# Will this change to a Trainium2 kernel pass its check?

The kernel runs 3 model parts in a row (sana, mpt1b, qwenmoe) on the 8 cores of one Trainium2 chip. It is written with Tile and Bass and kept as a source tree under src/, which a build step joins into one file. The check builds it, runs it in the instruction-level simulator with the race detector on, and compares the outputs with a reference. The source before the change passes.

## The change

~~~diff
--- /dev/null
+++ b/src/common/acts.py
@@ -0,0 +1,5 @@
+LOG_EXP = "natural_log_exp_and_others"
+GELU = "gelu_apprx_tanh_and_others"
+def use(k, tables):
+    k.nc.scalar.preload_act_table_set(tables)
+
--- a/src/qwenmoe/project.py
+++ b/src/qwenmoe/project.py
@@ -1,3 +1,4 @@
+from src.common.exchange import arrival
 from src.common.kit import ACT, ALU, BF, P
 from src.common.norm import inverse_root
 from src.common.pe import chain, flip
@@ -11,10 +12,12 @@
     for name in ("cos", "sin"):
         source = i["qwenmoe_" + name][:, :].to_broadcast([TOKENS, 64])
         nc.scalar.dma_start(out=b["q." + name][:], in_=source).then_inc(k.sem("q.angles"), 16)
+    nc.sync.wait_ge(k.sem("red_v"), 2)
     nc.sync.dma_start(out=b["q.res"][:], in_=b["m.ys"][1:ROWS:2, 0, :]).then_inc(k.sem("q.res"), 16)
 def norm(k):
     nc, b, a = k.nc, k.buf, k.sem("rms_a")
     rows = b["m.y1"][0:ROWS, 0].rearrange("p r c -> p (r c)")
+    nc.scalar.wait_ge(arrival(k, "y1", 0), 16)
     nc.scalar.activation(b["q.z"][:], rows, ACT.Square, accum_out=b["q.ss"][:]).then_inc(a, 1)
     nc.scalar.wait_ge(a, 1)
     inverse_root(nc, b["q.root"][:], b["q.ln"][:], b["q.ss"][:], b["eps"][0:ROWS, EPS : EPS + 1], a, 1, scale=1.0 / DIM)
--- a/src/sana/project.py
+++ b/src/sana/project.py
@@ -3,19 +3,20 @@
 from src.common.kit import ACT, BF, P
 from src.common.pe import chain, flip
 from src.common.stream import filled
-from src.sana.config import B_K, B_Q, B_V, BROW_PARTS, F_QUERY, GROUPS, HEAD_COLS, KV, QUERY
+from src.sana.config import B_K, B_O, B_Q, B_V, BROW_PARTS, COLS, F_QUERY, GROUPS, HEAD_COLS, KV, QUERY
 from src.sana.ln_in import NORM
 from src.sana.plan import HEAD_PARTS
-def load_rows(k, head0):
-    i, row = k.ins, k.buf["brow"]
-    at = 0
+def load_head_rows(k, head0):
+    row, at = k.buf["brow"], 0
     for name in ("sana_b_q", "sana_b_k", "sana_b_v"):
-        source = i[name][bass.ds(head0, HEAD_COLS)].unsqueeze(0)
-        k.nc.scalar.dma_start(out=row[0:1, at : at + HEAD_COLS], in_=source).then_inc(k.sem("brow"), 16)
+        source = k.ins[name][bass.ds(head0, HEAD_COLS)].unsqueeze(0)
+        k.nc.sync.dma_start(out=row[0:1, at : at + HEAD_COLS], in_=source).then_inc(k.sem("brow"), 16)
         at += HEAD_COLS
+def load_column_rows(k):
+    row, at = k.buf["brow"], B_O
     for name in ("sana_b_o", "sana_b_mup", "sana_b_mdown"):
-        k.nc.scalar.dma_start(out=row[0:1, at : at + 280], in_=i[name][:].unsqueeze(0)).then_inc(k.sem("brow"), 16)
-        at += 280
+        k.nc.scalar.dma_start(out=row[0:1, at : at + COLS], in_=k.ins[name][:].unsqueeze(0)).then_inc(k.sem("brow"), 16)
+        at += COLS
 def _pairs(k, t, weight, bias):
     h, w, b = k.buf["h"], k.buf[weight], k.buf
     pairs = [(h[:, t, c, :], w[:, c, :]) for c in range(17)]
--- a/src/schedule.py
+++ b/src/schedule.py
@@ -1,5 +1,5 @@
 from contextlib import ExitStack
-from src.common import consts, exchange, stream
+from src.common import acts, consts, exchange, stream
 from src.common.arena import open_arena, place
 from src.common.kit import Kit, P
 from src.mpt1b import alibi, attend, qkv
@@ -31,18 +31,15 @@
         place(k, m_plan.BUFFERS)
         place(k, q_plan.EARLY_BUFFERS)
         core = k.nc.sync.partition_id()
-        first = plan.loads(k, plan.first_column(k.nc.sync, core))
+        head0 = plan.first_column(k.nc.sync, core)
+        first = plan.loads(k, head0)
         m_first, m_ups = m_plan.loads(k)
         m_downs = m_plan.down_loads(k, (mpt.QKV[2], mpt.QKV[2], mpt.QKV[2] + 1, mpt.OUT[2]))
         q_early, q_loads = q_plan.early_loads(k), q_plan.loads(k)
         stream.place_loads(k, [*first, *m_first, *q_early, *m_ups, *m_downs])
         rows = [t[:] for t in (*k.buf.values(), *k.bank)]
-        place(k, m_plan.MLP_BUFFERS)
-        stream.place_loads(k, q_loads)
-        kept = ["m.h2T", "m.x1", *m_plan.MLP_BUFFERS, *(load[0] for load in (*m_ups, *m_downs, *q_loads))]
-        mlp = [t[:] for t in (*map(k.buf.get, kept), *k.bank[0:4])]
         with tc.tile_critical(name="rows", done={(k.sem("done.rows"), 1): rows}):
-            sana_loads(k, first, core)
+            sana_loads(k, first, core, head0)
             stream.issue(k, [*m_first, *q_early, *m_ups])
             sana(k)
             mpt_attention(k, core)
@@ -50,44 +47,55 @@
             k.nc.gpsimd.nop().then_inc(k.sem("done.rows"), 1)
         for t in range(4):
             k.nc.sync.dma_start(out=outs[0][t * P : (t + 1) * P, :], in_=k.buf["y0"][:, t].rearrange("p r c -> p (r c)"))
+        place(k, m_plan.MLP_BUFFERS)
+        place(k, q_plan.BUFFERS)
+        stream.place_loads(k, q_loads)
+        q_used = [*q_plan.BUFFERS, *(load[0] for load in (*q_early, *q_loads))]
+        kept = ["m.h2T", "m.x1", *m_plan.MLP_BUFFERS, *(load[0] for load in (*m_ups, *m_downs)), "ident", "ones", "cols", "eps", "q.delta", *q_used]
+        late = {n for n in q_used if n in ("q.mx", "q.mixO", "q.mixT", "q.ys", "q.y2", "q.pm")}
+        mlp = [t[:] for t in (*(k.buf[n] for n in kept if n not in late), *k.bank[0:6])]
         with tc.tile_critical(name="mlp", done={(k.sem("done.mlp"), 1): mlp}):
             stream.issue(k, q_loads)
             mpt_mlp(k)
             k.nc.gpsimd.nop().then_inc(k.sem("done.mlp"), 1)
         for t in range(3):
             k.nc.sync.dma_start(out=outs[1][t * P : (t + 1) * P, :], in_=k.buf["m.y1"][:, t].rearrange("p r c -> p (r c)"))
-        place(k, q_plan.BUFFERS)
-        kept = ["ident", "ones", "cols", "eps", "q.delta", "m.y1", "m.ys", *q_plan.BUFFERS, *(load[0] for load in (*q_early, *q_loads))]
-        decode = [t[:] for t in (*map(k.buf.get, kept), *k.bank[0:7])]
+        kept = ["ident", "q.delta", "q.pb", "q.pn", "q.v", "q.res", "q.V0", "q.V1", "q.wo", *late]
+        decode = [t[:] for t in (*map(k.buf.get, kept), *(k.bank[n] for n in (1, 2, 4, 6)))]
         with tc.tile_critical(name="decode", done={(k.sem("done.decode"), 1): decode}):
             qwen(k)
             k.nc.gpsimd.nop().then_inc(k.sem("done.decode"), 1)
         k.nc.sync.dma_start(out=outs[2][:, :], in_=k.buf["q.y2"][:].rearrange("t r c -> t (r c)"))
-def sana_loads(k, loads, core):
+def sana_loads(k, loads, core, head0):
     exchange.open_doors(k)
-    consts.load(k)
-    for t in range(4):
-        ln_in.load(k, t)
-        if t < 2:
-            stream.issue(k, loads[t : t + 1])
+    ln_in.load(k, 0)
+    project.load_head_rows(k, head0)
+    stream.issue(k, loads[0:1])
+    ln_in.load(k, 1)
+    stream.issue(k, loads[1:2])
+    ln_in.load(k, 2)
+    ln_in.load(k, 3)
     stream.issue(k, loads[2:3])
     out.load(k, core)
     stream.issue(k, loads[3:6])
-    project.load_rows(k, plan.first_column(k.nc.scalar, k.nc.scalar.partition_id()))
+    consts.load(k)
+    project.load_column_rows(k)
     alibi.load(k)
     keys.load(k)
 def sana(k):
+    acts.use(k, acts.LOG_EXP)
     state.clear(k)
     ln_mid.clear(k)
     up.clear(k)
-    consts.turn_vectors(k)
     ln_in.measure(k, 0)
     ln_in.normalize(k, 0)
     ln_in.measure(k, 1)
+    consts.turn_vectors(k)
+    ln_in.turn(k, 0)
     for t in range(4):
-        ln_in.turn(k, t)
         if t < 3:
             ln_in.normalize(k, t + 1)
+            ln_in.turn(k, t + 1)
         if t < 2:
             ln_in.measure(k, t + 2)
         project.keys_values(k, t)
@@ -118,11 +126,13 @@
     for t in range(1, 4):
         ln_mid.normalize(k, t)
         ln_mid.turn(k, t)
+    acts.use(k, acts.GELU)
     for t in range(4):
         up.step(k, t)
         if t:
             up.turn(k, t - 1)
     up.turn(k, 3)
+    acts.use(k, acts.LOG_EXP)
     for i in range(4):
         down.step(k, i)
 def mpt_attention(k, core):
@@ -130,11 +140,12 @@
         m_ln_in.keep_residual(k, i, core)
     m_ln_in.measure(k, 0)
     m_ln_in.normalize(k, 0)
+    m_ln_in.turn(k, 0)
     for i in range(3):
-        m_ln_in.turn(k, i)
         if i < 2:
             m_ln_in.measure(k, i + 1)
             m_ln_in.normalize(k, i + 1)
+            m_ln_in.turn(k, i + 1)
         qkv.step(k, i)
         if i:
             attend.score(k, i - 1)
@@ -159,24 +170,26 @@
         k.nc.gpsimd.wait_ge(exchange.arrival(k, "y0", t), 16)
     k.nc.gpsimd.wait_ge(k.sem("sent"), 16 * (SANA_SENDS + MPT_SENDS))
 def mpt_mlp(k):
+    acts.use(k, acts.GELU)
     for j in range(8):
         m_up.step(k, j)
-    for i in range(2):
-        m_down.step(k, i)
+    acts.use(k, acts.LOG_EXP)
+    q_project.load(k)
+    m_down.step(k, 0)
+    m_down.step(k, 1)
     m_down.reduce(k, 0)
     m_down.step(k, 2)
+    q_project.norm(k)
     m_down.reduce(k, 1)
+    q_project.project(k)
     m_down.reduce(k, 2)
+    q_project.rotate(k)
+    q_attend.score(k)
+    q_attend.soften(k)
     for i in range(3):
         k.nc.gpsimd.wait_ge(exchange.arrival(k, "y1", i), 16)
     k.nc.gpsimd.wait_ge(k.sem("sent"), 16 * (SANA_SENDS + MPT_SENDS + TAIL_SENDS))
 def qwen(k):
-    q_project.load(k)
-    q_project.norm(k)
-    q_project.project(k)
-    q_project.rotate(k)
-    q_attend.score(k)
-    q_attend.soften(k)
     q_attend.mix(k)
     q_attend.send(k)
     q_out.step(k)
~~~

## Review

The diff reorders loads in sana_loads and moves consts.turn_vectors after ln_in.measure for tiles 0 and 1 in src/schedule.py. What does consts.py load, on which queue, and what does turn_vectors wait for?

~~~text
$ cat -n src/common/consts.py | sed -n '1,70p'
1	import numpy as np
2	from src.common.arena import SIDE
3	from src.common.kit import BF, F32, P
4	from src.common.pe import flip
5	VECTORS = (
6	    ("sana_g_a", 0, 2240), ("sana_b_a", 18, 2240), ("sana_g_m", 36, 280), ("sana_b_m", 39, 280),
7	    ("mpt1b_g_a", 42, 2048), ("mpt1b_g_m", 58, 256), ("qwenmoe_g_a", 60, 2048),
8	)
9	ROWS = 76
10	VECTOR_PARTS = 11
11	BUFFERS = {
12	    "ident": ("keep", 0, (P, P), BF),
13	    "ones": ("keep", 256, (P, P), BF),
14	    "cols": ("keep", 512, (P, 80), F32),
15	    "eps": ("keep", 832, (P, 2), F32),
16	    "vecs": ("keep", 864, (ROWS, P), BF),
17	    "smask": ("keep", 1120, (P, 132), BF),
18	}
19	EPS = (1e-5, 1e-6)
20	def tables(k):
21	    heads = np.arange(P) // 32
22	    same = heads[:, None] == heads[None, :]
23	    mask = np.concatenate([same, heads[:, None] == np.arange(4)[None, :]], axis=1)
24	    k.table["eye"] = k.nc.inline_tensor(np.eye(P, dtype=np.float32), name="eye")
25	    k.table["smask"] = k.nc.inline_tensor(mask.astype(np.float32), name="smask")
26	def load(k):
27	    nc, b = k.nc, k.buf
28	    nc.gpsimd.dma_start(out=b["ident"][:], in_=k.table["eye"][:, :]).then_inc(k.sem("ident"), 16)
29	    nc.gpsimd.dma_start(out=b["smask"][:], in_=k.table["smask"][:, :]).then_inc(k.sem("smask"), 16)
30	    nc.vector.memset(b["vecs"][:], 0.0).then_inc(k.sem("const"), 1)
31	    nc.vector.memset(b["ones"][:], 1.0).then_inc(k.sem("const"), 1)
32	    for i, e in enumerate(EPS):
33	        last = nc.vector.memset(b["eps"][:, i : i + 1], e)
34	    last.then_inc(k.sem("const"), 1)
35	    nc.scalar.wait_ge(k.sem("const"), 1)
36	    for name, row, length in VECTORS:
37	        whole, source = length // P, k.ins[name]
38	        parts = [(b["vecs"][row : row + whole, :], source[0 : whole * P].rearrange("(k p) -> k p", p=P))]
39	        if length % P:
40	            parts.append((b["vecs"][row + whole : row + whole + 1, 0 : length % P], source[whole * P : length].unsqueeze(0)))
41	        for out, in_ in parts:
42	            nc.scalar.dma_start(out=out, in_=in_).then_inc(k.sem("vecs"), 16)
43	def turn_vectors(k):
44	    nc, b = k.nc, k.buf
45	    nc.tensor.wait_ge(k.sem("ident"), 16)
46	    nc.tensor.wait_ge(k.sem("vecs"), 16 * VECTOR_PARTS)
47	    bank = k.bank[SIDE][:].bitcast(BF)
48	    flip(nc, bank, [b["vecs"][:, :]], b["ident"]).then_inc(k.full[SIDE], 1)
49	    nc.vector.wait_ge(k.full[SIDE], 1)
50	    nc.vector.tensor_copy(b["cols"][:, 0:ROWS], bank[:, 0:ROWS]).then_inc(k.free[SIDE], 1)
~~~

consts.py lines 44-50 show turn_vectors flips vecs into bank SIDE, raises full[SIDE] and free[SIDE] by 1, and writes cols on the vector engine. In the old src/schedule.py, what stands around the first hunks?

~~~text
$ cat -n src/schedule.py | sed -n '1,80p'
1	from contextlib import ExitStack
2	from src.common import consts, exchange, stream
3	from src.common.arena import open_arena, place
4	from src.common.kit import Kit, P
5	from src.mpt1b import alibi, attend, qkv
6	from src.mpt1b import config as mpt
7	from src.mpt1b import down as m_down
8	from src.mpt1b import ln_in as m_ln_in
9	from src.mpt1b import ln_mid as m_ln_mid
10	from src.mpt1b import out as m_out
11	from src.mpt1b import plan as m_plan
12	from src.mpt1b import up as m_up
13	from src.qwenmoe import attend as q_attend
14	from src.qwenmoe import keys
15	from src.qwenmoe import out as q_out
16	from src.qwenmoe import plan as q_plan
17	from src.qwenmoe import project as q_project
18	from src.sana import down, ln_in, ln_mid, mix, out, plan, project, state, up
19	SANA_SENDS = 1 + 4 * 8
20	MPT_SENDS = 3 * 3
21	TAIL_SENDS = 3 * 2 + 1
22	def run(tc, ins, outs):
23	    with ExitStack() as stack:
24	        k = Kit(tc, ins, outs)
25	        open_arena(stack, k)
26	        consts.tables(k)
27	        alibi.table(k)
28	        keys.table(k)
29	        place(k, consts.BUFFERS)
30	        place(k, plan.BUFFERS)
31	        place(k, m_plan.BUFFERS)
32	        place(k, q_plan.EARLY_BUFFERS)
33	        core = k.nc.sync.partition_id()
34	        first = plan.loads(k, plan.first_column(k.nc.sync, core))
35	        m_first, m_ups = m_plan.loads(k)
36	        m_downs = m_plan.down_loads(k, (mpt.QKV[2], mpt.QKV[2], mpt.QKV[2] + 1, mpt.OUT[2]))
37	        q_early, q_loads = q_plan.early_loads(k), q_plan.loads(k)
38	        stream.place_loads(k, [*first, *m_first, *q_early, *m_ups, *m_downs])
39	        rows = [t[:] for t in (*k.buf.values(), *k.bank)]
40	        place(k, m_plan.MLP_BUFFERS)
41	        stream.place_loads(k, q_loads)
42	        kept = ["m.h2T", "m.x1", *m_plan.MLP_BUFFERS, *(load[0] for load in (*m_ups, *m_downs, *q_loads))]
43	        mlp = [t[:] for t in (*map(k.buf.get, kept), *k.bank[0:4])]
44	        with tc.tile_critical(name="rows", done={(k.sem("done.rows"), 1): rows}):
45	            sana_loads(k, first, core)
46	            stream.issue(k, [*m_first, *q_early, *m_ups])
47	            sana(k)
48	            mpt_attention(k, core)
49	            stream.issue(k, m_downs)
50	            k.nc.gpsimd.nop().then_inc(k.sem("done.rows"), 1)
51	        for t in range(4):
52	            k.nc.sync.dma_start(out=outs[0][t * P : (t + 1) * P, :], in_=k.buf["y0"][:, t].rearrange("p r c -> p (r c)"))
53	        with tc.tile_critical(name="mlp", done={(k.sem("done.mlp"), 1): mlp}):
54	            stream.issue(k, q_loads)
55	            mpt_mlp(k)
56	            k.nc.gpsimd.nop().then_inc(k.sem("done.mlp"), 1)
57	        for t in range(3):
58	            k.nc.sync.dma_start(out=outs[1][t * P : (t + 1) * P, :], in_=k.buf["m.y1"][:, t].rearrange("p r c -> p (r c)"))
59	        place(k, q_plan.BUFFERS)
60	        kept = ["ident", "ones", "cols", "eps", "q.delta", "m.y1", "m.ys", *q_plan.BUFFERS, *(load[0] for load in (*q_early, *q_loads))]
61	        decode = [t[:] for t in (*map(k.buf.get, kept), *k.bank[0:7])]
62	        with tc.tile_critical(name="decode", done={(k.sem("done.decode"), 1): decode}):
63	            qwen(k)
64	            k.nc.gpsimd.nop().then_inc(k.sem("done.decode"), 1)
65	        k.nc.sync.dma_start(out=outs[2][:, :], in_=k.buf["q.y2"][:].rearrange("t r c -> t (r c)"))
66	def sana_loads(k, loads, core):
67	    exchange.open_doors(k)
68	    consts.load(k)
69	    for t in range(4):
70	        ln_in.load(k, t)
71	        if t < 2:
72	            stream.issue(k, loads[t : t + 1])
73	    stream.issue(k, loads[2:3])
74	    out.load(k, core)
75	    stream.issue(k, loads[3:6])
76	    project.load_rows(k, plan.first_column(k.nc.scalar, k.nc.scalar.partition_id()))
77	    alibi.load(k)
78	    keys.load(k)
79	def sana(k):
80	    state.clear(k)
~~~

consts.py lines 46-50 show that turn_vectors uses full[SIDE], free[SIDE] and cols. The diff moves that call and also the turns. Which lines of src/ touch SIDE, the brow, const and ident semaphores, or define measure, normalize, turn and clear?

~~~text
$ grep -rnE 'SIDE\]|"brow"|"const"|sem\("ident|def (measure|normalize|turn|clear)|"cols"' src
src/mpt1b/ln_mid.py:7:def normalize(k, i):
src/mpt1b/ln_mid.py:9:def turn(k, i):
src/mpt1b/ln_in.py:12:def measure(k, i):
src/mpt1b/ln_in.py:15:def normalize(k, i):
src/mpt1b/ln_in.py:20:def turn(k, i):
src/mpt1b/attend.py:9:    nc.tensor.wait_ge(k.free[SIDE], TURN + i + 1)
src/mpt1b/qkv.py:23:        nc.scalar.wait_ge(k.full[SIDE], TURN + i - 1)
src/mpt1b/qkv.py:29:def turn(k, i):
src/mpt1b/qkv.py:33:    nc.tensor.wait_ge(k.free[SIDE], TURN + i)
src/mpt1b/qkv.py:34:    bank = k.bank[SIDE][:].bitcast(BF)
src/mpt1b/qkv.py:35:    flip(nc, bank, [b["m.qk"][:, i % 2, P * g : P * (g + 1)] for g in range(4)], b["ident"]).then_inc(k.full[SIDE], 1)
src/mpt1b/qkv.py:36:    nc.vector.wait_ge(k.full[SIDE], TURN + i + 1)
src/mpt1b/qkv.py:38:    nc.vector.tensor_copy(out, bank[:, 0:512].rearrange("p (g f) -> p g f", g=4)).then_inc(k.free[SIDE], 1)
src/qwenmoe/project.py:29:    gain = b["cols"][:, G_A : G_A + CHUNKS].unsqueeze(2).to_broadcast([P, CHUNKS, ROWS])
src/qwenmoe/keys.py:11:def turn(k, g):
src/sana/mix.py:9:        nc.tensor.wait_ge(k.free[SIDE], STATE + 1)
src/sana/mix.py:29:def turn(k, t):
src/sana/ln_mid.py:5:def clear(k):
src/sana/ln_mid.py:9:def normalize(k, t):
src/sana/ln_mid.py:11:def turn(k, t):
src/sana/project.py:10:    i, row = k.ins, k.buf["brow"]
src/sana/project.py:14:        k.nc.scalar.dma_start(out=row[0:1, at : at + HEAD_COLS], in_=source).then_inc(k.sem("brow"), 16)
src/sana/project.py:17:        k.nc.scalar.dma_start(out=row[0:1, at : at + 280], in_=i[name][:].unsqueeze(0)).then_inc(k.sem("brow"), 16)
src/sana/project.py:23:    pairs.append((b["ones"][0:1, :], b["brow"][0:1, bias : bias + HEAD_COLS]))
src/sana/project.py:29:        nc.tensor.wait_ge(k.sem("brow"), 16 * BROW_PARTS)
src/sana/project.py:30:        nc.tensor.wait_ge(k.sem("const"), 2)
src/sana/project.py:58:def turn_query(k, t):
src/sana/state.py:4:def clear(k):
src/sana/state.py:7:    nc, b, bank = k.nc, k.buf, k.bank[SIDE]
src/sana/state.py:10:    nc.tensor.wait_ge(k.free[SIDE], STATE)
src/sana/state.py:17:    last.then_inc(k.full[SIDE], 1)
src/sana/state.py:19:    nc.vector.wait_ge(k.full[SIDE], STATE + 1)
src/sana/state.py:24:    last.then_inc(k.free[SIDE], 1)
src/sana/plan.py:16:    "brow": ("keep", 1408, (1, BROW), BF),
src/sana/ln_in.py:8:def measure(k, t):
src/sana/ln_in.py:11:def normalize(k, t):
src/sana/ln_in.py:13:def turn(k, t):
src/sana/dense.py:17:    pairs.append((b["ones"][0:1, :], b["brow"][0:1, bias : bias + COLS]))
src/sana/up.py:7:def clear(k):
src/sana/up.py:19:def turn(k, t):
(63 lines in all)
~~~

The grep shows state.py, ln_in.py, qkv.py and attend.py on bank SIDE or the row norm, with brow waited at project.py line 29 and const at line 30. Open: whether ln_in.measure and normalize wait for eps, written at consts.py lines 32-34. What do sana/ln_in.py lines 8-14 call and wait for?

~~~text
$ cat -n src/sana/ln_in.py | sed -n '1,30p'
1	from src.common import ln_rows
2	from src.common.kit import P
3	from src.sana.config import B_A, DIM, G_A, LN_IN
4	NORM = ln_rows.RowNorm("ln", 448, 0, LN_IN, (range(0, 6), range(6, 12), range(12, 18)), DIM, G_A, B_A)
5	def load(k, t):
6	    rows = k.ins["sana_x"][t * P : (t + 1) * P, :]
7	    k.nc.sync.dma_start(out=k.buf["x"][:, t, :], in_=rows).then_inc(k.sem(f"x{t}"), 16)
8	def measure(k, t):
9	    k.nc.vector.wait_ge(k.sem(f"x{t}"), 16)
10	    ln_rows.measure(k, NORM, t, k.buf["x"][:, t, :])
11	def normalize(k, t):
12	    ln_rows.normalize(k, NORM, t, k.buf["x"][:, t, :], k.buf["x"][:, t, :])
13	def turn(k, t):
14	    ln_rows.turn(k, NORM, t, k.buf["x"][:, t, :], k.buf["h"][:, t])
~~~

The lines of consts.py show eps and cols written by the vector engine, cols at line 50, and the ln_in files define measure, normalize and turn. How does the common row norm order its reads of eps, its read of cols and its vector, scalar and tensor semaphores?

~~~text
$ cat -n src/common/ln_rows.py | sed -n '1,60p'
1	from dataclasses import dataclass
2	from src.common.kit import ACT, ALU, BF, P
3	from src.common.norm import inverse_root, stats
4	from src.common.pe import flip
5	@dataclass(frozen=True)
6	class RowNorm:
7	    tag: str
8	    piece: int
9	    eps: int
10	    first: int
11	    groups: tuple
12	    width: int
13	    gain: int
14	    bias: int | None
15	def measure(k, s, i, rows):
16	    nc, b = k.nc, k.buf
17	    v, a = k.sem(s.tag + "_v"), k.sem(s.tag + "_a")
18	    mv = b[s.tag + "mv"]
19	    stats(nc, b[s.tag + "st"][:, i], rows, s.piece).then_inc(v, 1)
20	    nc.vector.wait_ge(v, 2 * i + 1)
21	    nc.vector.bn_aggr(mv[:, i, :], b[s.tag + "st"][:, i].rearrange("p c s -> p (c s)")).then_inc(v, 1)
22	    nc.scalar.wait_ge(v, 2 * i + 2)
23	    out, scratch = b[s.tag + "r"][:, i : i + 1], b[s.tag + "tmp"][:, i : i + 1]
24	    inverse_root(nc, out, scratch, mv[:, i, 1:2], b["eps"][:, s.eps : s.eps + 1], a, 2 * i)
25	def normalize(k, s, i, rows, out):
26	    nc, b = k.nc, k.buf
27	    nc.vector.wait_ge(k.sem(s.tag + "_a"), 2 * i + 2)
28	    mean, root = b[s.tag + "mv"][:, i, 0:1], b[s.tag + "r"][:, i : i + 1]
29	    nc.vector.tensor_scalar(out, rows, mean, root, ALU.subtract, ALU.mult).then_inc(k.sem(s.tag + "_z"), 1)
30	def turn(k, s, i, rows, h):
31	    nc, b = k.nc, k.buf
32	    nc.tensor.wait_ge(k.sem(s.tag + "_z"), i + 1)
33	    for g, chunks in enumerate(s.groups):
34	        m = s.first + 3 * i + g
35	        bank = k.bank[4 + m % 3][:].bitcast(BF)
36	        if m >= 3:
37	            nc.tensor.wait_ge(k.free[4 + m % 3], m // 3)
38	        blocks = [rows[:, P * c : min(P * (c + 1), s.width)] for c in chunks]
39	        flip(nc, bank, blocks, b["ident"]).then_inc(k.full[4 + m % 3], 1)
40	        engine = nc.vector if g else nc.scalar
41	        engine.wait_ge(k.full[4 + m % 3], m // 3 + 1)
42	        for j, c in enumerate(chunks):
43	            w = blocks[j].shape[1]
44	            out, source = h[0:w, c, :], bank[0:w, P * j : P * (j + 1)]
45	            gain = b["cols"][0:w, s.gain + c : s.gain + c + 1]
46	            bias = None if s.bias is None else b["cols"][0:w, s.bias + c : s.bias + c + 1]
47	            if not g:
48	                last = nc.scalar.activation(out, source, ACT.Identity, bias=0.0 if bias is None else bias, scale=gain)
49	            elif bias is None:
50	                last = nc.vector.tensor_scalar(out, source, gain, None, ALU.mult)
51	            else:
52	                last = nc.vector.tensor_scalar(out, source, gain, bias, ALU.mult, ALU.add)
53	        last.then_inc(k.free[4 + m % 3], 1)
54	def wait_turned(k, s, i):
55	    for g in range(3):
56	        m = s.first + 3 * i + g
57	        k.nc.tensor.wait_ge(k.free[4 + m % 3], m // 3 + 1)
~~~

ln_rows.py line 32 waits on ln_z and line 41 on full of bank 4 + m % 3; the scalar read of cols at lines 45-48 has no wait on free[SIDE]. With turn_vectors after normalize(0), ln_z at 1 no longer follows cols. Does state.py, which waits on free[SIDE] at line 10, supply that order?

~~~text
$ cat -n src/sana/state.py | sed -n '1,40p'
1	from src.common.arena import SIDE
2	from src.common.kit import ALU
3	from src.sana.config import GROUPS, KV, STATE, TILES
4	def clear(k):
5	    k.nc.vector.memset(k.buf["saug"][:], 0.0)
6	def gather(k):
7	    nc, b, bank = k.nc, k.buf, k.bank[SIDE]
8	    for n in (KV + 6, KV + 7):
9	        nc.tensor.wait_ge(k.free[n % 4], n // 4 + 1)
10	    nc.tensor.wait_ge(k.free[SIDE], STATE)
11	    for g, w in GROUPS:
12	        cols = slice(128 * g, 128 * g + w)
13	        for out, right in ((bank[0:w, 129 * g : 129 * g + w], None), (bank[0:w, 129 * g + 128 : 129 * g + 129], b["ones"][:, 0:1])):
14	            for t in range(TILES):
15	                rhs = b["vt"][:, t, cols] if right is None else right
16	                last = nc.tensor.matmul(out, b["kt"][:, t, cols], rhs, start=t == 0, stop=t == TILES - 1)
17	    last.then_inc(k.full[SIDE], 1)
18	    nc.vector.wait_ge(k.sem("smask"), 16)
19	    nc.vector.wait_ge(k.full[SIDE], STATE + 1)
20	    for g, w in GROUPS:
21	        state, ksum = bank[0:w, 129 * g : 129 * g + w], bank[0:w, 129 * g + 128 : 129 * g + 129]
22	        nc.vector.tensor_tensor(b["saug"][0:w, g, 0:w], state, b["smask"][0:w, 0:w], op=ALU.mult)
23	        last = nc.vector.tensor_scalar(b["saug"][0:w, g, 128:132], b["smask"][0:w, 128:132], ksum, None, ALU.mult)
24	    last.then_inc(k.free[SIDE], 1)
~~~

ln_rows.py line 34 starts m at s.first, which is LN_IN in sana/ln_in.py line 4, and line 37 waits on free only for m of 3 or more. What values have LN_IN, STATE, TURN, SIDE, BROW_PARTS, B_O and COLS?

~~~text
$ grep -rnE '^(LN_IN|STATE|TURN|SIDE|BROW|BROW_PARTS|B_O|B_Q|COLS|HEAD_COLS|LN_MID|KEEP|REGIONS)\b|SIDE *=|, SIDE|B_Q,|BROW_PARTS|STATE,|TURN,' src
src/mpt1b/config.py:4:COLS = 256
src/mpt1b/config.py:10:LN_IN, PROBS, F_MID, FLIP_END = 28, 37, 43, 46
src/mpt1b/config.py:11:TURN, SIDE_END = 2, 5
src/qwenmoe/config.py:4:COLS = 256
src/sana/config.py:6:COLS = 280
src/sana/config.py:11:LN_IN, F_QUERY, F_MIX, F_MID, F_UP, FLIP_END = 0, 12, 16, 20, 24, 28
src/sana/config.py:12:STATE, SIDE_END = 1, 2
src/sana/config.py:14:B_Q, B_K, B_V, B_O, B_UP, B_DOWN, BROW = 0, 288, 576, 864, 1144, 1424, 1704
src/sana/config.py:15:BROW_PARTS = 6
src/sana/project.py:6:from src.sana.config import B_K, B_Q, B_V, BROW_PARTS, F_QUERY, GROUPS, HEAD_COLS, KV, QUERY
src/sana/project.py:29:        nc.tensor.wait_ge(k.sem("brow"), 16 * BROW_PARTS)
src/sana/state.py:3:from src.sana.config import GROUPS, KV, STATE, TILES
src/sana/dense.py:3:from src.sana.config import BROW_PARTS, COLS, REPEATED
src/common/arena.py:4:REGIONS = {"ring": 103_680, "a": 18_432, "b": 18_432, "c": 17_920, "keep": 18_432, "work": 35_904}
src/common/arena.py:5:ACC, FLIP, SIDE = (0, 1, 2, 3), (4, 5, 6), 7
~~~

ln_rows.py line 24 passes the scalar semaphore and eps to inverse_root, and line 19 calls stats. In the common norm file, does inverse_root or stats wait on const, or otherwise order the scalar engine behind the cols copy at consts.py line 50?

~~~text
$ cat -n src/common/norm.py | sed -n '1,40p'
1	from src.common.kit import ACT
2	def stats(nc, out, rows, width):
3	    for c in range(rows.shape[1] // width):
4	        last = nc.vector.bn_stats(out[:, c, :], rows[:, c * width : (c + 1) * width])
5	    return last
6	def inverse_root(nc, out, scratch, var, eps, sem, count, scale=1.0):
7	    nc.scalar.activation(scratch, var, ACT.Ln, bias=eps, scale=scale).then_inc(sem, 1)
8	    nc.scalar.wait_ge(sem, count + 1)
9	    nc.scalar.activation(out, scratch, ACT.Exp, scale=-0.5).then_inc(sem, 1)
~~~

norm.py lines 6-9 wait on the Ln count alone; config gives LN_IN 0 and arena gives FLIP banks 4, 5, 6 and SIDE 7, so tile 0 group 0 uses bank 4 with no free wait. Does flip in src/common/pe.py contain a wait that could order the scalar read of cols behind the vector copy?

~~~text
$ cat -n src/common/pe.py | sed -n '1,40p'
1	def chain(nc, out, pairs, close=True):
2	    for i, (lhsT, rhs) in enumerate(pairs):
3	        last = nc.tensor.matmul(out, lhsT, rhs, start=i == 0, stop=close and i == len(pairs) - 1)
4	    return last
5	def flip(nc, bank, blocks, ident, pitch=128):
6	    for j, block in enumerate(blocks):
7	        rows, w = block.shape[0], block.shape[1]
8	        last = nc.tensor.transpose(bank[0:w, j * pitch : j * pitch + rows], block, ident[0:rows, 0:rows])
9	    return last
~~~

The diff moves place(k, q_plan.BUFFERS) ahead of the mlp section, which could overlap live tiles or close a cycle of tile slots; arena.py lines 4-5 give the regions. What does placing do?

~~~text
$ cat -n src/common/arena.py | sed -n '1,60p'
1	from concourse import mybir
2	from src.common.kit import F32, P
3	BASE = 16_512
4	REGIONS = {"ring": 103_680, "a": 18_432, "b": 18_432, "c": 17_920, "keep": 18_432, "work": 35_904}
5	ACC, FLIP, SIDE = (0, 1, 2, 3), (4, 5, 6), 7
6	def start_of(region):
7	    names = list(REGIONS)
8	    return BASE + sum(REGIONS[n] for n in names[: names.index(region)])
9	def open_arena(stack, k):
10	    nc = k.nc
11	    assert nc.sbuf_base <= BASE, nc.sbuf_base
12	    slab = nc.sbuf_tensor("arena", [P, BASE + sum(REGIONS.values()) - nc.sbuf_base], mybir.dt.uint8)
13	    stack.enter_context(slab)
14	    k.bank = [stack.enter_context(nc.psum_tensor(f"bank{b}", [P, 512], F32)) for b in range(8)]
15	    k.full = [k.sem(f"full{b}") for b in range(8)]
16	    k.free = [k.sem(f"free{b}") for b in range(8)]
17	def place(k, buffers):
18	    for name, (region, offset, shape, dtype) in buffers.items():
19	        size = dtype_size(dtype)
20	        for n in shape[1:]:
21	            size *= n
22	        assert offset % 32 == 0 and offset + size <= REGIONS[region], (name, offset, size)
23	        k.buf[name] = k.nc.alloc_sbuf_tensor_at(name, list(shape), dtype, offset=start_of(region) + offset)
24	def dtype_size(dtype):
25	    return 4 if dtype == F32 else 2
~~~

The diff places q_plan.BUFFERS before the mlp section and names q.mx, q.mixO, q.mixT, q.ys, q.y2 and q.pm as late. At which regions and offsets do the buffers of the qwenmoe plan lie, and which loads does it name?

~~~text
$ cat -n src/qwenmoe/plan.py | sed -n '1,70p'
1	from src.common.kit import BF, F32, P
2	from src.mpt1b import config as mpt
3	from src.qwenmoe.config import CHUNKS, COLS, EXTRA, PAST, ROWS, TOKENS
4	from src.sana.config import KV
5	CORE = ("core_a", "core_b", "hbm")
6	SHARDS = {
7	    "qwenmoe_w_q": (None, CORE), "qwenmoe_w_k": (None, CORE), "qwenmoe_w_v": (None, CORE), "qwenmoe_w_o": (None, CORE),
8	    "qwenmoe_b_q": (CORE,), "qwenmoe_b_k": (CORE,), "qwenmoe_b_v": (CORE,),
9	    "qwenmoe_k_past": (None, CORE, None, None), "qwenmoe_v_past": (None, CORE, None, None),
10	}
11	EARLY_BUFFERS = {"q.delta": ("keep", 17504, (P, TOKENS, TOKENS), BF)}
12	BUFFERS = {
13	    "q.z": ("c", 0, (ROWS, 2048), BF),
14	    "q.h": ("c", 4096, (P, CHUNKS, ROWS), BF),
15	    "q.qk": ("c", 5120, (TOKENS, 4, 2, 64), F32),
16	    "q.v": ("c", 7168, (TOKENS, COLS), F32),
17	    "q.c": ("c", 8192, (TOKENS, 4, 2, 64), F32),
18	    "q.s": ("c", 10240, (TOKENS, 4, 2, 64), F32),
19	    "q.rot": ("c", 12288, (TOKENS, 4, 2, 64), F32),
20	    "q.qb": ("c", 14336, (TOKENS, COLS), BF),
21	    "q.qm": ("c", 14848, (P, 2, TOKENS, TOKENS), BF),
22	    "q.sc": ("b", 0, (TOKENS, 2, EXTRA), F32),
23	    "q.p": ("b", 2080, (TOKENS, 2, EXTRA), F32),
24	    "q.pb": ("b", 4160, (TOKENS, 2, PAST), BF),
25	    "q.pm": ("b", 5184, (P, 4, TOKENS, TOKENS), BF),
26	    "q.mx": ("b", 7232, (TOKENS, COLS), BF),
27	    "q.mixO": ("b", 7744, (P, 32), BF),
28	    "q.mixT": ("b", 7808, (P, 8, 32), BF),
29	    "q.ys": ("b", 8320, (TOKENS, COLS), BF),
30	    "q.y2": ("b", 8832, (TOKENS, 8, COLS), BF),
31	    "q.res": ("b", 12928, (TOKENS, COLS), BF),
32	    "q.prod": ("b", 16000, (TOKENS, 2, 128), F32),
33	    "q.ss": ("b", 13952, (ROWS, 1), F32),
34	    "q.ln": ("b", 13984, (ROWS, 1), F32),
35	    "q.root": ("b", 14016, (ROWS, 1), F32),
36	    "q.top": ("b", 14048, (TOKENS, 2), F32),
37	    "q.sum": ("b", 14080, (TOKENS, 2), F32),
38	    "q.inv": ("b", 14112, (TOKENS, 2), F32),
39	    "q.pn": ("b", 14144, (TOKENS, 2), F32),
40	    "q.brow": ("b", 14208, (1, 3 * COLS), BF),
41	    "q.cos": ("b", 15744, (TOKENS, 64), BF),
42	    "q.sin": ("b", 15872, (TOKENS, 64), BF),
43	}
44	def _chunks(source):
45	    return lambda slot: [(slot[:, :, :], source.rearrange("(c p) n -> p c n", p=P))]
46	def _cache(source):
47	    return lambda slot: [(slot[:, :, :], source.rearrange("b h (p s) e -> p (b h) (s e)", p=P))]
48	def cache_loads(k, which, slots, after):
49	    past = k.ins[f"qwenmoe_{which}_past"]
50	    name = which.upper()
51	    return [(f"q.{name}{j}", slots[j], (16, 256), _cache(past[8 * j : 8 * j + 8]), after[j]) for j in range(2)]
52	def early_loads(k):
53	    return cache_loads(k, "k", (0, 1), (KV + 6, KV + 7))
54	def loads(k):
55	    i, square = k.ins, (CHUNKS, COLS)
56	    projections = [(f"q.w{n}", 2 + j, square, _chunks(i[f"qwenmoe_w_{n}"][:, :]), mpt.UP + 2 * j + 1) for j, n in enumerate("qkvo")]
57	    return projections + cache_loads(k, "v", (6, 7), (mpt.DOWN + 11, mpt.DOWN + 11))
~~~

qwenmoe/project.py is changed to wait on red_v at 2 and on the y1 arrival of tile 0, and the source of q.res is m.ys. In mpt1b/plan.py, where do m.ys, m.y1 and MLP_BUFFERS lie, so that an overlap with the qwenmoe buffers can be judged?

~~~text
$ cat -n src/mpt1b/plan.py | sed -n '1,70p'
1	from src.common.kit import BF, F32, P
2	from src.mpt1b.config import CHUNKS, COLS, DIM, TILES
3	from src.sana.config import DOWN, KV, OUT, QUERY, UP
4	CORE = ("core_a", "core_b", "hbm")
5	SHARDS = {
6	    "mpt1b_w_q": (None, CORE), "mpt1b_w_k": (None, CORE), "mpt1b_w_v": (None, CORE), "mpt1b_w_o": (None, CORE),
7	    "mpt1b_g_m": (CORE,), "mpt1b_w_up": (None, CORE), "mpt1b_w_down": (CORE, None), "mpt1b_slope": (CORE,),
8	}
9	BUFFERS = {
10	    "m.h": ("a", 0, (P, TILES, CHUNKS, P), BF),
11	    "m.mixT": ("b", 4608, (P, TILES, CHUNKS, P), BF),
12	    "m.h2T": ("a", 0, (P, TILES, CHUNKS, P), BF),
13	    "m.res": ("keep", 4832, (P, TILES, COLS), BF),
14	    "m.x1": ("keep", 7072, (P, TILES, COLS), F32),
15	    "m.alibi": ("keep", 13120, (P, 2, 384), F32),
16	    "m.slope": ("keep", 16192, (P, 2), BF),
17	    "m.neg": ("keep", 17472, (P, 2), F32),
18	    "mmidst": ("keep", 16224, (P, TILES, 1, 6), F32),
19	    "mmidgot": ("keep", 16320, (P, TILES, 8, 6), F32),
20	    "mlnst": ("keep", 16896, (P, TILES, 4, 6), F32),
21	    "mlnmv": ("keep", 17184, (P, TILES, 2), F32),
22	    "mlntmp": ("keep", 17216, (P, TILES), F32),
23	    "mlnr": ("keep", 17248, (P, TILES), F32),
24	    "mmidmv": ("keep", 17280, (P, TILES, 2), F32),
25	    "mmidtmp": ("keep", 17312, (P, TILES), F32),
26	    "mmidr": ("keep", 17344, (P, TILES), F32),
27	    "m.max": ("keep", 17376, (P, 6), F32),
28	    "m.sum": ("keep", 17408, (P, 6), F32),
29	    "m.inv": ("keep", 17440, (P, 6), F32),
30	    "m.qkT": ("work", 0, (P, 4, TILES * P), BF),
31	    "m.v": ("work", 3072, (P, TILES, COLS), BF),
32	    "m.s": ("work", 4608, (P, 2, 384), F32),
33	    "m.p": ("work", 7680, (P, 2, 384), BF),
34	    "m.pT": ("work", 9216, (P, 2, 384), BF),
35	    "m.mixO": ("work", 10976, (P, TILES, COLS), BF),
36	    "m.zs": ("work", 14048, (P, 2, COLS), BF),
37	    "m.h2O": ("work", 15200, (P, TILES, COLS), BF),
38	    "m.z": ("work", 24736, (P, 2, DIM), BF),
39	    "m.gap": ("work", 24736, (P, 2, 384), F32),
40	    "m.qk": ("work", 32928, (P, 2, 512), BF),
41	}
42	MLP_BUFFERS = {
43	    "m.part": ("b", 0, (P, TILES, DIM), BF),
44	    "m.got": ("work", 24736, (P, 2, 8, COLS), BF),
45	    "m.y1": ("a", 0, (P, TILES, 8, COLS), BF),
46	    "m.ys": ("work", 12512, (P, TILES, COLS), BF),
47	    "m.hidT": ("work", 16736, (P, 8, TILES * P), BF),
48	    "m.total": ("work", 4608, (P, 2, COLS), F32),
49	}
50	def _chunks(source):
51	    return lambda slot: [(slot[:, :, :], source.rearrange("(c p) n -> p c n", p=P))]
52	def loads(k):
53	    i, square = k.ins, (CHUNKS, COLS)
54	    first = [(f"m.w{n}", 6 + j, square, _chunks(i[f"mpt1b_w_{n}"][:, :]), None) for j, n in enumerate("qkvo")]
55	    free = (QUERY + 3, OUT + 3, UP + 3, DOWN + 3)
56	    up = [(f"m.up{j}", 2 + j, square, _chunks(i["mpt1b_w_up"][:, COLS * j : COLS * (j + 1)]), free[j]) for j in range(4)]
57	    return first, up
58	def down_loads(k, last):
59	    w = k.ins["mpt1b_w_down"]
60	    return [(f"m.down{j}", 6 + j, (2, DIM), _chunks(w[COLS * j : COLS * (j + 1), :]), last[j]) for j in range(4)]
61	assert KV == 0
~~~

pe.py lines 5-9 hold no wait, so the race on cols stays open. arena.py lines 17-23 place by fixed offset. The plans put q.sc, q.p and q.pb at bytes 0 to 5184 of region b, over m.part from byte 0; who orders them was not read. Does the check report a data race?

## Verdict

1. The change moves consts.turn_vectors in sana from before ln_in.measure(0) to after ln_in.measure(1), directly before ln_in.turn(0).
2. Before, the vector engine copied cols (consts.py 49-50) ahead of normalize(0), which raises ln_z (ln_rows.py 29). The tensor engine waits for ln_z (line 32), then raises full of bank 4, for which the scalar engine waits (line 41). That chain put the scalar read of cols (lines 45-48) after the copy.
3. Now ln_z reaches 1 before the copy. The tensor engine flips vecs into bank 7 (SIDE), then tile 0 group 0 into bank 4 (LN_IN 0, m 0, no free wait). The vector copy follows full[7], the scalar read follows full[4], and neither follows the other. pe.flip has no wait. The scalar wait in measure(1), ln_v at 4 (line 22), is met by bn_aggr, ahead of the copy. No wait on free[7] stands between. The hazard should fire.
4. eps: the memsets precede bn_stats on the vector engine, and the scalar engine waits for ln_v, so this is closed if engine order counts. Vector reads of cols in groups 1 and 2 follow the copy on their own engine.
5. Open: q.sc, q.p and q.pb (region b, 0 to 5184) over m.part before its sends are waited for; the brow split over two queues, with 6 parts in total; the red_v count at 2; the moved done lists. Except for brow, their deciding lines were not read.
6. The unordered cols access weighs most.

Forecast: data race.

## The check

~~~text
tile_stack_sana_mpt1b_qwenmoe.py: 40 modules, 1426 lines
E   concourse.bass_interp.WorkerRaceCondition: Worker process crashed during simulation: 1 (exit code 1), 2 (exit code 1), 3 (exit code 1), 4 (exit code 1), 5 (exit code 1), 6 (exit code 1), 7 (exit code 1), 8 (exit code 1)
E   Worker 1 raised bass_rust.RaceCondition: Single-core race (core 0)
E   READ(timed_kernel/cols_96) without proper synchronization with prior op WRITE(timed_kernel/cols_96) which is DVE instruction #21, but this READ is only synchronized with DVE instructions through #19.
E   Prior Instruction I-314 : DVE TensorCopy wait:S[full7]>=1 out=[dt.float32@timed_kernel/cols_96_set:[[80, 128], [1, 76]]] in=[dt.bfloat16@bank7_set:[[1024, 128], [1, 76]]]  update:S[free7]++1 layer=timed_kernel
E   Current Instruction I-336 : DVE TensorScalarPtr wait:S[full5]>=1 out=[dt.bfloat16@timed_kernel/h_101_set+768:[[9216, 128], [1, 128]]] in=[dt.bfloat16@bank5_set:[[1024, 128], [1, 128]], dt.float32@timed_kernel/cols_96_set+6:[[80, 128], [1, 1]], dt.float32@timed_kernel/cols_96_set+24:[[80, 128], [1, 1]]] op0=AluOpType.mult reverse0=False op1=AluOpType.add reverse1=False apply_transpose=False is_tensor_scalar_addr=False is_scalar_tensor_tensor=False is_tensor_tensor_scan=False negate_second_output=False  layer=timed_kernel
E   Prior WRITE AP: PhysicalAccessPattern(ap=[[80, 128], [1, 76]], offset=0, dtype=dt.float32, dynamic_ap_info=None, memref='timed_kernel/cols_96', memsetref='timed_kernel/cols_96_set', shape_register=None, bass_ap=None)
E   Current READ AP: PhysicalAccessPattern(ap=[[80, 128], [1, 1]], offset=6, dtype=dt.float32, dynamic_ap_info=None, memref='timed_kernel/cols_96', memsetref='timed_kernel/cols_96_set', shape_register=None, bass_ap=None)
E   Shadow view of prior WRITE:107
E   Shadow view of current READ:111
E   Prior Instruction Traceback:
E     File "test_sim_stack_sana_mpt1b_qwenmoe.py", line 1161, in test_tile_stack_sana_mpt1b_qwenmoe
E       _rtest()
E     File "test_sim_stack_sana_mpt1b_qwenmoe.py", line 867, in test_tile_stack_sana_mpt1b_qwenmoe
E       _ret = tile_stack_sana_mpt1b_qwenmoe_kernel(tc, ins, outs)
E     File "src/main.py:8, in tile_stack_sana_mpt1b_qwenmoe_kernel
E       schedule__run(tc, ins, outs)
E     File "src/schedule.py:44, in schedule__run
E       schedule__sana(k)
E     File "src/schedule.py:93, in schedule__sana
E       common_consts__turn_vectors(k)
E     File "src/common/consts.py:50, in common_consts__turn_vectors
E       nc.vector.tensor_copy(b["cols"][:, 0:common_consts__ROWS], bank[:, 0:common_consts__ROWS]).then_inc(k.free[common_arena__SIDE], 1)
E   Current Instruction Traceback:
E     File "test_sim_stack_sana_mpt1b_qwenmoe.py", line 1161, in test_tile_stack_sana_mpt1b_qwenmoe
E       _rtest()
E     File "test_sim_stack_sana_mpt1b_qwenmoe.py", line 867, in test_tile_stack_sana_mpt1b_qwenmoe
E       _ret = tile_stack_sana_mpt1b_qwenmoe_kernel(tc, ins, outs)
E     File "src/main.py:8, in tile_stack_sana_mpt1b_qwenmoe_kernel
E       schedule__run(tc, ins, outs)
E     File "src/schedule.py:44, in schedule__run
E       schedule__sana(k)
E     File "src/schedule.py:94, in schedule__sana
E       sana_ln_in__turn(k, 0)
E     File "src/sana/ln_in.py:14, in sana_ln_in__turn
E       common_ln_rows__turn(k, sana_ln_in__NORM, t, k.buf["x"][:, t, :], k.buf["h"][:, t])
E     File "src/common/ln_rows.py:52, in common_ln_rows__turn
E       last = nc.vector.tensor_scalar(out, source, gain, bias, common_kit__ALU.mult, common_kit__ALU.add)
E   caused by RuntimeError: in instruction I-336: OpDebugInfo(OpDebugInfoData { op_name: None, tensorizer_id: None, filename: Some("tile_stack_sana_mpt1b_qwenmoe.py"), lineno: Some(545), bass_funcname: Some("common_ln_rows__turn"), kernel_name: Some("test_tile_stack_sana_mpt1b_qwenmoe:timed_kernel"), 
E   (The other workers' errors are in this exception's `raised`, and on stderr.)
1 failed
~~~

## Finding the cause

The check reported a data race on cols between the vector copy at consts.py line 50 and the vector read at ln_rows.py line 52, so the engine's own order did not by itself clear this pair. Does one tensor wait on free[SIDE] after the copy order the scalar and vector reads alike, and does anything else fail?

The message names the write of cols by the vector TensorCopy (consts.py 50, wait full7, raises free7) and the vector read at ln_rows.py 52 in turn(0), which waits for full5 and is synchronized only through DVE instruction 19, ahead of the copy at 21. The change put turn_vectors after normalize(0) and measure(1). Before, ln_z (ln_rows.py 29) was raised after the copy, the tensor engine waited for it at line 32, and full of banks 4 to 6 carried that order to the scalar and vector readers. Now ln_z at 1 precedes the copy. The scalar read at line 48 has the same gap. A tensor wait for free[SIDE] at 1 before the first turn puts the copy ahead of full4 and full5 again.

~~~diff
--- a/src/common/consts.py
+++ b/src/common/consts.py
@@ -48,4 +48,5 @@
     flip(nc, bank, [b["vecs"][:, :]], b["ident"]).then_inc(k.full[SIDE], 1)
     nc.vector.wait_ge(k.full[SIDE], 1)
     nc.vector.tensor_copy(b["cols"][:, 0:ROWS], bank[:, 0:ROWS]).then_inc(k.free[SIDE], 1)
+    nc.tensor.wait_ge(k.free[SIDE], 1)
 
~~~

The race on cols should disappear for the scalar and vector readers of turn(0), because their full counts now follow the copy. The check likely passes. The remaining risk is the overlap of q.sc, q.p and q.pb with m.part in region b, whose ordering lines were not read.

~~~text
tile_stack_sana_mpt1b_qwenmoe.py: 40 modules, 1427 lines
E   concourse.bass_interp.WorkerRaceCondition: Worker process crashed during simulation: 2 (exit code 1), 3 (exit code 1), 4 (exit code 1), 5 (exit code 1), 6 (exit code 1), 7 (exit code 1), 8 (exit code 1)
E   Worker 2 raised bass_rust.RaceCondition: Single-core race (core 1)
E   WRITE(timed_kernel/q.p_2201) without proper synchronization with prior op READ(timed_kernel/m.part_2185) that updates sent to 704, but this WRITE only waited on sent >= 672. The prior op reads the source of core 1's remote-DMA group 43: 8 of 8 directions arrived; core 1 semaphore 214: arrival value 2, this WRITE is ordered after 16; core 3 semaphore 214: arrival value 16, this WRITE is ordered after 0; core 6 semaphore 214: arrival value 16, this WRITE is ordered after 0; core 4 semaphore 214: arrival value 16, this WRITE is ordered after 0; core 0 semaphore 214: arrival value 16, this WRITE is ordered after 0; core 7 semaphore 214: arrival value 16, this WRITE is ordered after 0; core 2 semaphore 214: arrival value 16, this WRITE is ordered after 0; core 5 semaphore 214: arrival value 16, this WRITE is ordered after 0 (semaphore values counted in increments since the start of the program).
E   Prior Instruction I-2522 :  PL RemoteDMABroadcastHostgenTriggerAnt wait:S[free0]>=17 out=[dt.bfloat16@timed_kernel/m.got_2186_set+2048:[[4096, 128], [1, 2048]]] in=[dt.bfloat16@timed_kernel/m.part_2185_set+2048:[[6144, 128], [1, 2048]]] contiguous_bytes=512 remote_sem=214 remote_sem_name=got.mpart1 local_sem_update=SyncUpdate(sync_type='semaphore', id=119, ant_name='sent', update_mode='sem-add-imm', update_value=16, update_reg=None) src_stride_d=512 src_stride_i=262144 src_stride_j=0 dst_stride_s=512 dst_stride_i=262144 dst_stride_j=0 dim_i=128 dim_j=1 dst_shared=False cce=0 cce_dtype=0 replica_group_size=8 port_peer_only=False  layer=timed_kernel
E   Current Instruction I-2749 : ACT Activation out=[dt.float32@timed_kernel/q.p_2201_set+260:[[520, 16], [1, 257]], dt.float32@timed_kernel/q.sum_2215_set+1:[[2, 16], [1, 1]]] in=[dt.float32@timed_kernel/q.sc_2200_set+260:[[520, 16], [1, 257]], dt.float32@timed_kernel/q.top_2214_set+1:[[2, 16], [1, 1]], 1, 0] func=ActivationFunctionType.Exp  update:S[att_a]++1 layer=timed_kernel
E   Prior READ AP: PhysicalAccessPattern(ap=[[6144, 128], [1, 256]], offset=2048, dtype=dt.bfloat16, dynamic_ap_info=None, memref='timed_kernel/m.part_2185', memsetref='timed_kernel/m.part_2185_set', shape_register=None, bass_ap=None)
E   Current WRITE AP: PhysicalAccessPattern(ap=[[520, 16], [1, 257]], offset=260, dtype=dt.float32, dynamic_ap_info=None, memref='timed_kernel/q.p_2201', memsetref='timed_kernel/q.p_2201_set', shape_register=None, bass_ap=None)
E   Shadow view of prior READ:1618
E   Shadow view of current WRITE:1867
E   Prior Instruction Traceback:
E     File "test_sim_stack_sana_mpt1b_qwenmoe.py", line 1161, in test_tile_stack_sana_mpt1b_qwenmoe
E       _rtest()
E     File "test_sim_stack_sana_mpt1b_qwenmoe.py", line 867, in test_tile_stack_sana_mpt1b_qwenmoe
E       _ret = tile_stack_sana_mpt1b_qwenmoe_kernel(tc, ins, outs)
E     File "src/main.py:8, in tile_stack_sana_mpt1b_qwenmoe_kernel
E       schedule__run(tc, ins, outs)
E     File "src/schedule.py:59, in schedule__run
E       schedule__mpt_mlp(k)
E     File "src/schedule.py:179, in schedule__mpt_mlp
E       mpt1b_down__step(k, 1)
E     File "src/mpt1b/down.py:31, in mpt1b_down__step
E       common_exchange__scatter_columns(k, b["m.got"][:, i % 2], b["m.part"][:, i, :], common_exchange__arrival(k, "mpart", i))
E     File "src/common/exchange.py:15, in common_exchange__scatter_columns
E       common_exchange___send(k, dst, src, sem, rearrange="R p (S f) -> S p R f")
E     File "src/common/exchange.py:9, in common_exchange___send
E       return k.nc.gpsimd.remote_dma_broadcast_einops(dst, src, remote_sem=sem, local_sem=k.sem("sent"), **pattern)
E     File "concourse/bass.py", line 830, in remote_dma_broadcast_einops
E   Current Instruction Traceback:
E     File "test_sim_stack_sana_mpt1b_qwenmoe.py", line 1161, in test_tile_stack_sana_mpt1b_qwenmoe
E       _rtest()
E     File "test_sim_stack_sana_mpt1b_qwenmoe.py", line 867, in test_tile_stack_sana_mpt1b_qwenmoe
E       _ret = tile_stack_sana_mpt1b_qwenmoe_kernel(tc, ins, outs)
E     File "src/main.py:8, in tile_stack_sana_mpt1b_qwenmoe_kernel
E       schedule__run(tc, ins, outs)
E     File "src/schedule.py:59, in schedule__run
E       schedule__mpt_mlp(k)
E     File "src/schedule.py:188, in schedule__mpt_mlp
E       qwenmoe_attend__soften(k)
E     File "src/qwenmoe/attend.py:44, in qwenmoe_attend__soften
E       nc.scalar.activation(p, s, common_kit__ACT.Exp, bias=b["q.top"][:, h : h + 1], accum_out=b["q.sum"][:, h : h + 1]).then_inc(a, 1)
E   caused by RuntimeError: in instruction I-2749: OpDebugInfo(OpDebugInfoData { op_name: None, tensorizer_id: None, filename: Some("tile_stack_sana_mpt1b_qwenmoe.py"), lineno: Some(814), bass_funcname: Some("qwenmoe_attend__soften"), kernel_name: Some("test_tile_stack_sana_mpt1b_qwenmoe:timed_kernel"), 
E   (The other workers' errors are in this exception's `raised`, and on stderr.)
1 failed
~~~

The wait cured the race on cols; the new race is q.p, written at qwenmoe/attend.py line 44, against the send of m.part tile 1 from mpt1b/down.py line 31, with sent waited only to 672. What do step and reduce in mpt1b/down.py wait for, and in what order?

~~~text
$ cat -n src/mpt1b/down.py | sed -n '1,70p'
1	from src.common.exchange import arrival, gather_rows, return_credit, scatter_columns
2	from src.common.kit import ALU, AX, P
3	from src.common.pe import chain
4	from src.common.stream import filled
5	from src.mpt1b.config import DOWN, UP
6	def step(k, i):
7	    nc, b = k.nc, k.buf
8	    if i == 0:
9	        for n in range(UP, UP + 8):
10	            nc.tensor.wait_ge(k.free[n % 4], n // 4 + 1)
11	    for c in range(4):
12	        n, cols = DOWN + 4 * i + c, slice(512 * c, 512 * (c + 1))
13	        if i == 0 and c == 0:
14	            for j in range(4):
15	                nc.tensor.wait_ge(filled(k, f"m.down{j}"), 16)
16	        nc.tensor.wait_ge(k.free[n % 4], n // 4)
17	        acc = k.bank[n % 4]
18	        pairs = [(b["m.hidT"][:, r, P * i : P * (i + 1)], b[f"m.down{r // 2}"][:, r % 2, cols]) for r in range(8)]
19	        chain(nc, acc[:, :], pairs).then_inc(k.full[n % 4], 1)
20	        out = b["m.part"][:, i, cols]
21	        if c % 2:
22	            nc.vector.wait_ge(k.full[n % 4], n // 4 + 1)
23	            nc.vector.tensor_copy(out, acc[:, :]).then_inc(k.free[n % 4], 1)
24	        else:
25	            nc.scalar.wait_ge(k.full[n % 4], n // 4 + 1)
26	            nc.scalar.copy(out, acc[:, :]).then_inc(k.free[n % 4], 1)
27	    for n in range(DOWN + 4 * i, DOWN + 4 * i + 4):
28	        nc.gpsimd.wait_ge(k.free[n % 4], n // 4 + 1)
29	    if i == 2:
30	        nc.gpsimd.wait_ge(k.sem("m.credit"), 16)
31	    scatter_columns(k, b["m.got"][:, i % 2], b["m.part"][:, i, :], arrival(k, "mpart", i))
32	def reduce(k, i):
33	    nc, b, v = k.nc, k.buf, k.sem("red_v")
34	    x1 = b["m.x1"][:, i, :]
35	    nc.vector.wait_ge(arrival(k, "mpart", i), 16)
36	    total = b["m.total"][:, i % 2, :]
37	    nc.vector.tensor_reduce(total, b["m.got"][:, i % 2].rearrange("p r f -> p f r"), AX.X, ALU.add).then_inc(v, 1)
38	    nc.vector.wait_ge(v, 2 * i + 1)
39	    nc.vector.tensor_tensor(b["m.ys"][:, i, :], total, x1, op=ALU.add).then_inc(v, 1)
40	    if i == 0:
41	        nc.gpsimd.wait_ge(v, 1)
42	        return_credit(k, "m.credit")
43	    nc.gpsimd.wait_ge(v, 2 * i + 2)
44	    gather_rows(k, b["m.y1"][:, i], b["m.ys"][:, i, :], arrival(k, "y1", i))
~~~

The race names q.p at qwenmoe/attend.py line 44, in region b at byte 2080, over m.part. Which region b buffers do score, soften and mix write, on which engines, and which of them run before the final wait on sent?

~~~text
$ cat -n src/qwenmoe/attend.py | sed -n '1,80p'
1	from src.common.exchange import arrival, gather_rows
2	from src.common.kit import ACT, ALU, AX, BF, P
3	from src.common.pe import chain, flip
4	from src.common.stream import filled
5	from src.qwenmoe.config import COLS, F_MIX, F_PROBS, F_QUERY, HEAD, KEYS, MIX, PAST, SCALE, SCORE, TOKENS
6	def score(k):
7	    nc, b, v, m = k.nc, k.buf, k.sem("att_v"), F_QUERY
8	    bank = k.bank[4 + m % 3][:].bitcast(BF)
9	    nc.tensor.wait_ge(k.sem("rot_v"), 5)
10	    nc.tensor.wait_ge(k.free[4 + m % 3], m // 3)
11	    blocks = [b["q.qb"][:, HEAD * h : HEAD * (h + 1)] for h in range(2)]
12	    flip(nc, bank, blocks, b["ident"], pitch=TOKENS).then_inc(k.full[4 + m % 3], 1)
13	    nc.vector.wait_ge(k.sem("delta"), 16)
14	    nc.vector.wait_ge(k.full[4 + m % 3], m // 3 + 1)
15	    queries = bank[:, 0:32].rearrange("p (h b) -> p h b", h=2).unsqueeze(3).to_broadcast([P, 2, TOKENS, TOKENS])
16	    own = b["q.delta"][:].unsqueeze(1).to_broadcast([P, 2, TOKENS, TOKENS])
17	    nc.vector.tensor_tensor(b["q.qm"][:], queries, own, op=ALU.mult).then_inc(k.free[4 + m % 3], 1)
18	    nc.tensor.wait_ge(k.free[4 + m % 3], m // 3 + 1)
19	    for g in range(5, 8):
20	        m = KEYS + g
21	        nc.tensor.wait_ge(k.free[4 + m % 3], m // 3 + 1)
22	    for h in range(2):
23	        n = SCORE + h
24	        nc.tensor.wait_ge(k.free[n % 4], n // 4)
25	        pairs = [(b["q.qm"][:, h, s, :], b[f"q.K{s // 8}"][:, 2 * (s % 8) + h, :]) for s in range(TOKENS)]
26	        chain(nc, k.bank[n % 4][0:TOKENS, 0:PAST], pairs).then_inc(k.full[n % 4], 1)
27	    rot = b["q.rot"][:].rearrange("t g s e -> t g (s e)")
28	    for h in range(2):
29	        new = b["q.sc"][:, h, PAST : PAST + 1]
30	        nc.vector.tensor_tensor_reduce(b["q.prod"][:, h], rot[:, h], rot[:, 2 + h], SCALE, 0.0, ALU.mult, ALU.add, new).then_inc(v, 1)
31	    for h in range(2):
32	        n = SCORE + h
33	        nc.vector.wait_ge(k.full[n % 4], n // 4 + 1)
34	        nc.vector.tensor_scalar(b["q.sc"][:, h, 0:PAST], k.bank[n % 4][0:TOKENS, 0:PAST], SCALE, None, ALU.mult).then_inc(k.free[n % 4], 1)
35	    nc.vector.wait_ge(v, 2)
36	    for n in (SCORE, SCORE + 1):
37	        nc.vector.wait_ge(k.free[n % 4], n // 4 + 1)
38	    nc.vector.tensor_reduce(b["q.top"][:], b["q.sc"][:, :, 0 : PAST + 1], AX.X, ALU.max, negate=True).then_inc(v, 1)
39	def soften(k):
40	    nc, b, v, a = k.nc, k.buf, k.sem("att_v"), k.sem("att_a")
41	    nc.scalar.wait_ge(v, 3)
42	    for h in range(2):
43	        p, s = b["q.p"][:, h, 0 : PAST + 1], b["q.sc"][:, h, 0 : PAST + 1]
44	        nc.scalar.activation(p, s, ACT.Exp, bias=b["q.top"][:, h : h + 1], accum_out=b["q.sum"][:, h : h + 1]).then_inc(a, 1)
45	    nc.vector.wait_ge(a, 2)
46	    nc.vector.reciprocal(b["q.inv"][:], b["q.sum"][:]).then_inc(v, 1)
47	    nc.vector.wait_ge(v, 4)
48	    nc.vector.tensor_tensor(b["q.pn"][:], b["q.p"][:, :, PAST], b["q.inv"][:], op=ALU.mult).then_inc(v, 1)
49	    for h in range(2):
50	        nc.vector.tensor_scalar(b["q.pb"][:, h, :], b["q.p"][:, h, 0:PAST], b["q.inv"][:, h : h + 1], None, ALU.mult).then_inc(v, 1)
51	def mix(k):
52	    nc, b, m, n = k.nc, k.buf, F_PROBS, MIX
53	    bank = k.bank[4 + m % 3][:].bitcast(BF)
54	    nc.tensor.wait_ge(k.sem("att_v"), 7)
55	    nc.tensor.wait_ge(k.free[4 + m % 3], m // 3)
56	    blocks = [b["q.pb"][:, h, P * s : P * (s + 1)] for h in range(2) for s in range(2)]
57	    flip(nc, bank, blocks, b["ident"], pitch=TOKENS).then_inc(k.full[4 + m % 3], 1)
58	    nc.vector.wait_ge(k.full[4 + m % 3], m // 3 + 1)
59	    probs = bank[:, 0:64].rearrange("p (g b) -> p g b", g=4).unsqueeze(3).to_broadcast([P, 4, TOKENS, TOKENS])
60	    own = b["q.delta"][:].unsqueeze(1).to_broadcast([P, 4, TOKENS, TOKENS])
61	    nc.vector.tensor_tensor(b["q.pm"][:], probs, own, op=ALU.mult).then_inc(k.free[4 + m % 3], 1)
62	    nc.tensor.wait_ge(k.free[4 + m % 3], m // 3 + 1)
63	    for j in range(2):
64	        nc.tensor.wait_ge(filled(k, f"q.V{j}"), 16)
65	    nc.tensor.wait_ge(k.free[n % 4], n // 4)
66	    for h in range(2):
67	        pairs = [
68	            (b["q.pm"][:, 2 * h + s, t, :], b[f"q.V{t // 8}"][:, 2 * (t % 8) + h, P * s : P * (s + 1)])
69	            for t in range(TOKENS)
70	            for s in range(2)
71	        ]
72	        last = chain(nc, k.bank[n % 4][0:TOKENS, HEAD * h : HEAD * (h + 1)], pairs)
73	    last.then_inc(k.full[n % 4], 1)
74	    nc.vector.wait_ge(k.free[4 + m % 3], m // 3 + 1)
75	    nc.vector.wait_ge(k.full[n % 4], n // 4 + 1)
76	    for h in range(2):
77	        cols = slice(HEAD * h, HEAD * (h + 1))
78	        last = nc.vector.scalar_tensor_tensor(b["q.mx"][:, cols], b["q.v"][:, cols], b["q.pn"][:, h : h + 1], k.bank[n % 4][0:TOKENS, cols], ALU.mult, ALU.add)
79	    last.then_inc(k.free[n % 4], 1)
80	def send(k):
~~~

The change runs q_project.norm and project amid the down reduces and rotate after them, with q.z in region c and q.brow in region b at 14208. Which buffers does qwenmoe/project.py read and write, and what does each step wait for?

~~~text
$ cat -n src/qwenmoe/project.py | sed -n '1,80p'
1	from src.common.exchange import arrival
2	from src.common.kit import ACT, ALU, BF, P
3	from src.common.norm import inverse_root
4	from src.common.pe import chain, flip
5	from src.common.stream import filled
6	from src.qwenmoe.config import ANGLE_PARTS, BIAS_PARTS, CHUNKS, COLS, DIM, EPS, G_A, QK, RMS, ROWS, TOKENS, V
7	def load(k):
8	    nc, b, i = k.nc, k.buf, k.ins
9	    for j, name in enumerate("qkv"):
10	        source = i[f"qwenmoe_b_{name}"][:].unsqueeze(0)
11	        nc.scalar.dma_start(out=b["q.brow"][0:1, COLS * j : COLS * (j + 1)], in_=source).then_inc(k.sem("q.brow"), 16)
12	    for name in ("cos", "sin"):
13	        source = i["qwenmoe_" + name][:, :].to_broadcast([TOKENS, 64])
14	        nc.scalar.dma_start(out=b["q." + name][:], in_=source).then_inc(k.sem("q.angles"), 16)
15	    nc.sync.wait_ge(k.sem("red_v"), 2)
16	    nc.sync.dma_start(out=b["q.res"][:], in_=b["m.ys"][1:ROWS:2, 0, :]).then_inc(k.sem("q.res"), 16)
17	def norm(k):
18	    nc, b, a = k.nc, k.buf, k.sem("rms_a")
19	    rows = b["m.y1"][0:ROWS, 0].rearrange("p r c -> p (r c)")
20	    nc.scalar.wait_ge(arrival(k, "y1", 0), 16)
21	    nc.scalar.activation(b["q.z"][:], rows, ACT.Square, accum_out=b["q.ss"][:]).then_inc(a, 1)
22	    nc.scalar.wait_ge(a, 1)
23	    inverse_root(nc, b["q.root"][:], b["q.ln"][:], b["q.ss"][:], b["eps"][0:ROWS, EPS : EPS + 1], a, 1, scale=1.0 / DIM)
24	    nc.vector.wait_ge(a, 3)
25	    nc.vector.tensor_scalar(b["q.z"][:], rows, b["q.root"][:], None, ALU.mult).then_inc(k.sem("rms_z"), 1)
26	    bank = k.bank[4 + RMS % 3][:].bitcast(BF)
27	    nc.tensor.wait_ge(k.sem("rms_z"), 1)
28	    nc.tensor.wait_ge(k.free[4 + RMS % 3], RMS // 3)
29	    blocks = [b["q.z"][:, P * c : P * (c + 1)] for c in range(CHUNKS)]
30	    flip(nc, bank, blocks, b["ident"], pitch=ROWS).then_inc(k.full[4 + RMS % 3], 1)
31	    nc.vector.wait_ge(k.full[4 + RMS % 3], RMS // 3 + 1)
32	    gain = b["cols"][:, G_A : G_A + CHUNKS].unsqueeze(2).to_broadcast([P, CHUNKS, ROWS])
33	    turned = bank[:, 0 : CHUNKS * ROWS].rearrange("p (c t) -> p c t", c=CHUNKS)
34	    nc.vector.tensor_tensor(b["q.h"][:], turned, gain, op=ALU.mult).then_inc(k.free[4 + RMS % 3], 1)
35	def project(k):
36	    nc, b = k.nc, k.buf
37	    nc.tensor.wait_ge(k.free[4 + RMS % 3], RMS // 3 + 1)
38	    nc.tensor.wait_ge(k.sem("q.brow"), 16 * BIAS_PARTS)
39	    for n, names in ((QK, "qk"), (V, "v")):
40	        nc.tensor.wait_ge(k.free[n % 4], n // 4)
41	        for g, name in enumerate(names):
42	            nc.tensor.wait_ge(filled(k, "q.w" + name), 16)
43	            pairs = [(b["q.h"][:, c, 1:ROWS:2], b["q.w" + name][:, c, :]) for c in range(CHUNKS)]
44	            at = COLS * "qkv".index(name)
45	            pairs.append((b["ones"][0:1, 0:TOKENS], b["q.brow"][0:1, at : at + COLS]))
46	            last = chain(nc, k.bank[n % 4][0:TOKENS, COLS * g : COLS * (g + 1)], pairs)
47	        last.then_inc(k.full[n % 4], 1)
48	    nc.vector.wait_ge(k.full[QK % 4], QK // 4 + 1)
49	    flat = b["q.qk"][:].rearrange("t g s e -> t (g s e)")
50	    nc.vector.tensor_copy(flat, k.bank[QK % 4][0:TOKENS, :]).then_inc(k.free[QK % 4], 1)
51	    nc.scalar.wait_ge(k.full[V % 4], V // 4 + 1)
52	    nc.scalar.copy(b["q.v"][:], k.bank[V % 4][0:TOKENS, 0:COLS]).then_inc(k.free[V % 4], 1)
53	def rotate(k):
54	    nc, b, v = k.nc, k.buf, k.sem("rot_v")
55	    eight = lambda x: b[x][:].rearrange("t g s e -> t (g s) e")
56	    nc.vector.wait_ge(k.sem("q.angles"), 16 * ANGLE_PARTS)
57	    nc.vector.wait_ge(k.free[QK % 4], QK // 4 + 1)
58	    for out, angle in (("q.c", "q.cos"), ("q.s", "q.sin")):
59	        nc.vector.tensor_tensor(eight(out), eight("q.qk"), b[angle][:].unsqueeze(1).to_broadcast([TOKENS, 8, 64]), op=ALU.mult).then_inc(v, 1)
60	    nc.vector.wait_ge(v, 2)
61	    c, s, rot = b["q.c"], b["q.s"], b["q.rot"]
62	    nc.vector.tensor_tensor(rot[:, :, 0, :], c[:, :, 0, :], s[:, :, 1, :], op=ALU.subtract).then_inc(v, 1)
63	    nc.vector.tensor_tensor(rot[:, :, 1, :], c[:, :, 1, :], s[:, :, 0, :], op=ALU.add).then_inc(v, 1)
64	    nc.vector.wait_ge(v, 4)
65	    nc.vector.tensor_copy(b["q.qb"][:], rot[:, 0:2].rearrange("t g s e -> t (g s e)")).then_inc(v, 1)
~~~

The race detector counts the sends through the sent semaphore, raised by exchange.py line 9. How do the sends and arrivals in common/exchange.py pair with sent?

~~~text
$ cat -n src/common/exchange.py | sed -n '1,50p'
1	from src.common.kit import CORES
2	GROUP = [list(range(CORES))]
3	ARRIVED = 16
4	def arrival(k, what, t):
5	    return k.sem(f"got.{what}{t}")
6	def open_doors(k):
7	    k.nc.gpsimd.remote_sem_update_broadcast(k.sem("door"), k.sem("sent"), bir_kernel_barrier=GROUP)
8	def _send(k, dst, src, sem, **pattern):
9	    return k.nc.gpsimd.remote_dma_broadcast_einops(dst, src, remote_sem=sem, local_sem=k.sem("sent"), **pattern)
10	def gather_rows(k, dst, src, sem):
11	    _send(k, dst, src, sem, repeat="R p f -> S p R f")
12	def gather_rest(k, dst, src, sem):
13	    _send(k, dst, src, sem, repeat="R (h p) f -> S (R p) h f", sizes=dict(h=2))
14	def scatter_columns(k, dst, src, sem):
15	    _send(k, dst, src, sem, rearrange="R p (S f) -> S p R f")
16	def return_credit(k, name):
17	    k.nc.gpsimd.remote_sem_update_broadcast(k.sem(name), k.sem("sent"))
~~~

The race compares q.p with the m.part send, counted by sent at 672 and 704. Which lines of src/ place buffers in regions b, c or a, so that a free byte range can be judged?

~~~text
$ grep -rnE 'sem\("sent|\("(b|c|a)", [0-9]+|SENDS' src
src/mpt1b/plan.py:10:    "m.h": ("a", 0, (P, TILES, CHUNKS, P), BF),
src/mpt1b/plan.py:11:    "m.mixT": ("b", 4608, (P, TILES, CHUNKS, P), BF),
src/mpt1b/plan.py:12:    "m.h2T": ("a", 0, (P, TILES, CHUNKS, P), BF),
src/mpt1b/plan.py:43:    "m.part": ("b", 0, (P, TILES, DIM), BF),
src/mpt1b/plan.py:45:    "m.y1": ("a", 0, (P, TILES, 8, COLS), BF),
src/qwenmoe/plan.py:13:    "q.z": ("c", 0, (ROWS, 2048), BF),
src/qwenmoe/plan.py:14:    "q.h": ("c", 4096, (P, CHUNKS, ROWS), BF),
src/qwenmoe/plan.py:15:    "q.qk": ("c", 5120, (TOKENS, 4, 2, 64), F32),
src/qwenmoe/plan.py:16:    "q.v": ("c", 7168, (TOKENS, COLS), F32),
src/qwenmoe/plan.py:17:    "q.c": ("c", 8192, (TOKENS, 4, 2, 64), F32),
src/qwenmoe/plan.py:18:    "q.s": ("c", 10240, (TOKENS, 4, 2, 64), F32),
src/qwenmoe/plan.py:19:    "q.rot": ("c", 12288, (TOKENS, 4, 2, 64), F32),
src/qwenmoe/plan.py:20:    "q.qb": ("c", 14336, (TOKENS, COLS), BF),
src/qwenmoe/plan.py:21:    "q.qm": ("c", 14848, (P, 2, TOKENS, TOKENS), BF),
src/qwenmoe/plan.py:22:    "q.sc": ("b", 0, (TOKENS, 2, EXTRA), F32),
src/qwenmoe/plan.py:23:    "q.p": ("b", 2080, (TOKENS, 2, EXTRA), F32),
src/qwenmoe/plan.py:24:    "q.pb": ("b", 4160, (TOKENS, 2, PAST), BF),
src/qwenmoe/plan.py:25:    "q.pm": ("b", 5184, (P, 4, TOKENS, TOKENS), BF),
src/qwenmoe/plan.py:26:    "q.mx": ("b", 7232, (TOKENS, COLS), BF),
src/qwenmoe/plan.py:27:    "q.mixO": ("b", 7744, (P, 32), BF),
src/qwenmoe/plan.py:28:    "q.mixT": ("b", 7808, (P, 8, 32), BF),
src/qwenmoe/plan.py:29:    "q.ys": ("b", 8320, (TOKENS, COLS), BF),
src/qwenmoe/plan.py:30:    "q.y2": ("b", 8832, (TOKENS, 8, COLS), BF),
src/qwenmoe/plan.py:31:    "q.res": ("b", 12928, (TOKENS, COLS), BF),
src/qwenmoe/plan.py:32:    "q.prod": ("b", 16000, (TOKENS, 2, 128), F32),
src/qwenmoe/plan.py:33:    "q.ss": ("b", 13952, (ROWS, 1), F32),
src/qwenmoe/plan.py:34:    "q.ln": ("b", 13984, (ROWS, 1), F32),
src/qwenmoe/plan.py:35:    "q.root": ("b", 14016, (ROWS, 1), F32),
src/qwenmoe/plan.py:36:    "q.top": ("b", 14048, (TOKENS, 2), F32),
src/qwenmoe/plan.py:37:    "q.sum": ("b", 14080, (TOKENS, 2), F32),
src/qwenmoe/plan.py:38:    "q.inv": ("b", 14112, (TOKENS, 2), F32),
src/qwenmoe/plan.py:39:    "q.pn": ("b", 14144, (TOKENS, 2), F32),
src/qwenmoe/plan.py:40:    "q.brow": ("b", 14208, (1, 3 * COLS), BF),
src/qwenmoe/plan.py:41:    "q.cos": ("b", 15744, (TOKENS, 64), BF),
src/qwenmoe/plan.py:42:    "q.sin": ("b", 15872, (TOKENS, 64), BF),
src/sana/plan.py:10:    "x": ("c", 0, (P, TILES, DIM), BF),
src/sana/plan.py:11:    "h": ("a", 0, (P, TILES, CHUNKS, P), BF),
src/sana/plan.py:12:    "mixT": ("b", 0, (P, TILES, CHUNKS, P), BF),
src/sana/plan.py:13:    "h2T": ("a", 0, (P, TILES, CHUNKS, P), BF),
src/sana/plan.py:14:    "hidT": ("b", 0, (P, TILES, CHUNKS, P), BF),
(50 lines in all)
~~~

exchange.py line 9 raises sent per send; norm line 20 waits for y1 tile 0, which needs each core's reduce(0), so bytes 0-4096 of region b are ordered, but q.p ends at 4160 and q.pb lies at 4160-5184. Which sana buffers occupy region c from 15872, a candidate range?

~~~text
$ cat -n src/sana/plan.py | sed -n '1,60p'
1	import concourse.bass as bass
2	from src.common.kit import BF, F32, P
3	from src.sana.config import BROW, CHUNKS, COLS, DIM, HEAD_COLS, REPEATED, TILES
4	CORE = ("core_a", "core_b", "hbm")
5	SHARDS = {
6	    "sana_w_o": (None, CORE), "sana_b_o": (CORE,), "sana_g_m": (CORE,), "sana_b_m": (CORE,),
7	    "sana_w_mup": (None, CORE), "sana_b_mup": (CORE,), "sana_w_mdown": (None, CORE), "sana_b_mdown": (CORE,),
8	}
9	BUFFERS = {
10	    "x": ("c", 0, (P, TILES, DIM), BF),
11	    "h": ("a", 0, (P, TILES, CHUNKS, P), BF),
12	    "mixT": ("b", 0, (P, TILES, CHUNKS, P), BF),
13	    "h2T": ("a", 0, (P, TILES, CHUNKS, P), BF),
14	    "hidT": ("b", 0, (P, TILES, CHUNKS, P), BF),
15	    "y0": ("c", 0, (P, TILES, 8, COLS), BF),
16	    "brow": ("keep", 1408, (1, BROW), BF),
17	    "xres": ("keep", 4832, (P, TILES, COLS), BF),
18	    "x1": ("keep", 7072, (P, TILES, COLS), F32),
19	    "lnst": ("keep", 11552, (P, TILES, 5, 6), F32),
20	    "lnmv": ("keep", 12032, (P, TILES, 2), F32),
21	    "lntmp": ("keep", 12064, (P, TILES), F32),
22	    "lnr": ("keep", 12096, (P, TILES), F32),
23	    "midst": ("keep", 12128, (P, TILES, 1, 6), F32),
24	    "midgot": ("keep", 12224, (P, TILES, 8, 6), F32),
25	    "midmv": ("keep", 12992, (P, TILES, 2), F32),
26	    "midtmp": ("keep", 13024, (P, TILES), F32),
27	    "midr": ("keep", 13056, (P, TILES), F32),
28	    "kt": ("work", 0, (P, TILES, HEAD_COLS), BF),
29	    "vt": ("work", 2304, (P, TILES, HEAD_COLS), BF),
30	    "qs": ("work", 4608, (P, 2, HEAD_COLS), BF),
31	    "qT": ("work", 5760, (P, 3, TILES * P), BF),
32	    "saug": ("work", 8832, (P, 3, 132), BF),
33	    "den": ("work", 9632, (P, 2, 3, 4), F32),
34	    "rec": ("work", 9728, (P, 2, 3, 4), F32),
35	    "ms": ("work", 9824, (P, 2, HEAD_COLS), BF),
36	    "mixO": ("work", 10976, (P, TILES, 256), BF),
37	    "mixR": ("work", 13024, (32, TILES, P), BF),
38	    "zs": ("work", 14048, (P, 2, HEAD_COLS), BF),
39	    "h2O": ("work", 15200, (P, TILES, 256), BF),
40	    "h2R": ("work", 17248, (32, TILES, P), BF),
41	    "hs": ("work", 18272, (P, 2, HEAD_COLS), BF),
42	    "hidO": ("work", 19424, (P, TILES, 256), BF),
43	    "hidR": ("work", 21472, (32, TILES, P), BF),
44	    "ys": ("work", 22496, (P, TILES, COLS), BF),
45	}
46	def first_column(engine, core):
47	    first = core * HEAD_COLS - ((core + 1) >> 3) * REPEATED
48	    return engine.snap(first.with_bounds(min_val=0, max_val=DIM - HEAD_COLS))
49	def _heads(source, head0):
50	    cols = bass.ds(head0, HEAD_COLS)
51	    return lambda slot: [
52	        (slot[:, 0:17, :], source[0:2176, cols].rearrange("(k p) c -> p k c", p=P)),
53	        (slot[0:64, 17, :], source[2176:DIM, cols]),
54	    ]
55	def _by_core(source, rows):
56	    per = source[0 : rows * (DIM // rows)].rearrange("(r f) c -> r f c", f=rows)
57	    n = DIM // rows
58	    def parts(slot):
59	        out = [(slot[:, g : 2 * n : 2, :], per[:, P * g : P * (g + 1), :].rearrange("r p c -> p r c")) for g in range(2)]
60	        for r in range(7):
~~~

q.sc and q.p are sized by EXTRA in qwenmoe/plan.py lines 22-24. What are the values of EXTRA, PAST, TOKENS, COLS, SCORE and MIX in qwenmoe/config.py?

~~~text
$ grep -rnE = src/qwenmoe/config.py
1:TOKENS = 16
2:DIM = 2048
3:CHUNKS = 16
4:COLS = 256
5:HEAD = 128
6:PAST = 256
7:SCALE = 0.088388348
8:ROWS = 32
9:QK, V, SCORE, MIX, OUT, ACC_END = 69, 70, 71, 73, 74, 75
10:KEYS, RMS, F_QUERY, F_PROBS, F_MIX, FLIP_END = 46, 54, 55, 56, 57, 58
11:G_A = 60
12:BIAS_PARTS, ANGLE_PARTS = 3, 2
13:EPS = 1
14:EXTRA = 260
15:EARLY = ("q.K0", "q.K1")
~~~

Region b and c bytes may be used by further tiles, since the last list of src/ was cut at 40 of 50 lines. Which other lines of src/ place a buffer in region c, or read x or q.prod?

~~~text
$ grep -rnE 'buf\["x"\]|b\["x"\]|q\.prod|q\.pb|"q\.p"|\("c",' src
src/qwenmoe/plan.py:13:    "q.z": ("c", 0, (ROWS, 2048), BF),
src/qwenmoe/plan.py:14:    "q.h": ("c", 4096, (P, CHUNKS, ROWS), BF),
src/qwenmoe/plan.py:15:    "q.qk": ("c", 5120, (TOKENS, 4, 2, 64), F32),
src/qwenmoe/plan.py:16:    "q.v": ("c", 7168, (TOKENS, COLS), F32),
src/qwenmoe/plan.py:17:    "q.c": ("c", 8192, (TOKENS, 4, 2, 64), F32),
src/qwenmoe/plan.py:18:    "q.s": ("c", 10240, (TOKENS, 4, 2, 64), F32),
src/qwenmoe/plan.py:19:    "q.rot": ("c", 12288, (TOKENS, 4, 2, 64), F32),
src/qwenmoe/plan.py:20:    "q.qb": ("c", 14336, (TOKENS, COLS), BF),
src/qwenmoe/plan.py:21:    "q.qm": ("c", 14848, (P, 2, TOKENS, TOKENS), BF),
src/qwenmoe/plan.py:23:    "q.p": ("b", 2080, (TOKENS, 2, EXTRA), F32),
src/qwenmoe/plan.py:24:    "q.pb": ("b", 4160, (TOKENS, 2, PAST), BF),
src/qwenmoe/plan.py:32:    "q.prod": ("b", 16000, (TOKENS, 2, 128), F32),
src/qwenmoe/attend.py:30:        nc.vector.tensor_tensor_reduce(b["q.prod"][:, h], rot[:, h], rot[:, 2 + h], SCALE, 0.0, ALU.mult, ALU.add, new).then_inc(v, 1)
src/qwenmoe/attend.py:43:        p, s = b["q.p"][:, h, 0 : PAST + 1], b["q.sc"][:, h, 0 : PAST + 1]
src/qwenmoe/attend.py:48:    nc.vector.tensor_tensor(b["q.pn"][:], b["q.p"][:, :, PAST], b["q.inv"][:], op=ALU.mult).then_inc(v, 1)
src/qwenmoe/attend.py:50:        nc.vector.tensor_scalar(b["q.pb"][:, h, :], b["q.p"][:, h, 0:PAST], b["q.inv"][:, h : h + 1], None, ALU.mult).then_inc(v, 1)
src/qwenmoe/attend.py:56:    blocks = [b["q.pb"][:, h, P * s : P * (s + 1)] for h in range(2) for s in range(2)]
src/sana/plan.py:10:    "x": ("c", 0, (P, TILES, DIM), BF),
src/sana/plan.py:15:    "y0": ("c", 0, (P, TILES, 8, COLS), BF),
src/sana/ln_in.py:7:    k.nc.sync.dma_start(out=k.buf["x"][:, t, :], in_=rows).then_inc(k.sem(f"x{t}"), 16)
src/sana/ln_in.py:10:    ln_rows.measure(k, NORM, t, k.buf["x"][:, t, :])
src/sana/ln_in.py:12:    ln_rows.normalize(k, NORM, t, k.buf["x"][:, t, :], k.buf["x"][:, t, :])
src/sana/ln_in.py:14:    ln_rows.turn(k, NORM, t, k.buf["x"][:, t, :], k.buf["h"][:, t])
src/schedule.py:63:        kept = ["ident", "q.delta", "q.pb", "q.pn", "q.v", "q.res", "q.V0", "q.V1", "q.wo", *late]
~~~

config.py gives EXTRA 260 and PAST 256; in region c, q.qm ends at 15872, and x and y0 span that region as they do for q.z. Does moving q.p and q.pb off m.part tile 1, and q.prod to make room, cure the race, and does another appear?

The message names q.p, written by the scalar Exp of soften (attend.py 44), against the send of m.part tile 1 (down.py 31), which reads its source. The change runs score and soften ahead of the gpsimd waits that end mpt_mlp; before, they followed those waits. What orders them now is the y1 tile 0 arrival (project.py 20): each core sends it after reduce(0), which waits for mpart 0. That covers tile 0, not tile 1. The patch puts q.p at 16000 to 18080, q.pb at 2080 to 3104 in tile 0's bytes, and q.prod in region c at 15872 to 16896, past q.qm.

~~~diff
--- a/src/qwenmoe/plan.py
+++ b/src/qwenmoe/plan.py
@@ -20,8 +20,8 @@
     "q.qb": ("c", 14336, (TOKENS, COLS), BF),
     "q.qm": ("c", 14848, (P, 2, TOKENS, TOKENS), BF),
     "q.sc": ("b", 0, (TOKENS, 2, EXTRA), F32),
-    "q.p": ("b", 2080, (TOKENS, 2, EXTRA), F32),
-    "q.pb": ("b", 4160, (TOKENS, 2, PAST), BF),
+    "q.p": ("b", 16000, (TOKENS, 2, EXTRA), F32),
+    "q.pb": ("b", 2080, (TOKENS, 2, PAST), BF),
     "q.pm": ("b", 5184, (P, 4, TOKENS, TOKENS), BF),
     "q.mx": ("b", 7232, (TOKENS, COLS), BF),
     "q.mixO": ("b", 7744, (P, 32), BF),
@@ -29,7 +29,7 @@
     "q.ys": ("b", 8320, (TOKENS, COLS), BF),
     "q.y2": ("b", 8832, (TOKENS, 8, COLS), BF),
     "q.res": ("b", 12928, (TOKENS, COLS), BF),
-    "q.prod": ("b", 16000, (TOKENS, 2, 128), F32),
+    "q.prod": ("c", 15872, (TOKENS, 2, 128), F32),
     "q.ss": ("b", 13952, (ROWS, 1), F32),
     "q.ln": ("b", 13984, (ROWS, 1), F32),
     "q.root": ("b", 14016, (ROWS, 1), F32),
~~~

The race of q.p with m.part tile 1 should disappear, since no buffer that score or soften writes then lies in bytes 4096 to 12288 of region b. The check likely passes. The least certain part is the order of the late decode tiles q.pm to q.y2 behind the sends of m.part.

~~~text
tile_stack_sana_mpt1b_qwenmoe.py: 40 modules, 1427 lines
Relative error of output 0 in the simulator: 2.832e-03
Relative error of output 1 in the simulator: 4.246e-03
Relative error of output 2 in the simulator: 5.215e-03
1 passed
~~~

The fix was run again with one part left out at a time (lines of the changed kernel):
- src/common/consts.py:51: needed; without it: E   concourse.bass_interp.WorkerRaceCondition: Worker process crashed during simulation: 1 (exit code 1), 2 (exit code 1), 3 (exit code 1), 4 (exit code 1), 5 (exit code 1), 6 (exit code 1), 7 (exit c
- src/qwenmoe/plan.py:23: needed; without it: E   concourse.bass_interp.WorkerRaceCondition: Worker process crashed during simulation: 1 (exit code 1), 2 (exit code 1), 4 (exit code 1), 5 (exit code 1), 6 (exit code 1), 7 (exit code 1)
- src/qwenmoe/plan.py:32: not needed, the check passes without it.

What is left of the fix, which passes:

~~~diff
--- a/src/common/consts.py
+++ b/src/common/consts.py
@@ -48,4 +48,5 @@
     flip(nc, bank, [b["vecs"][:, :]], b["ident"]).then_inc(k.full[SIDE], 1)
     nc.vector.wait_ge(k.full[SIDE], 1)
     nc.vector.tensor_copy(b["cols"][:, 0:ROWS], bank[:, 0:ROWS]).then_inc(k.free[SIDE], 1)
+    nc.tensor.wait_ge(k.free[SIDE], 1)
 
--- a/src/qwenmoe/plan.py
+++ b/src/qwenmoe/plan.py
@@ -20,8 +20,8 @@
     "q.qb": ("c", 14336, (TOKENS, COLS), BF),
     "q.qm": ("c", 14848, (P, 2, TOKENS, TOKENS), BF),
     "q.sc": ("b", 0, (TOKENS, 2, EXTRA), F32),
-    "q.p": ("b", 2080, (TOKENS, 2, EXTRA), F32),
-    "q.pb": ("b", 4160, (TOKENS, 2, PAST), BF),
+    "q.p": ("b", 16000, (TOKENS, 2, EXTRA), F32),
+    "q.pb": ("b", 2080, (TOKENS, 2, PAST), BF),
     "q.pm": ("b", 5184, (P, 4, TOKENS, TOKENS), BF),
     "q.mx": ("b", 7232, (TOKENS, COLS), BF),
     "q.mixO": ("b", 7744, (P, 32), BF),
~~~

## Why

The change put turn_vectors after normalize(0), so ln_z reached 1 before the vector copy into cols, and full4 and full5 in ln_rows.turn no longer covered it; the first run reported the vector read behind full5. A tensor wait for free7 at 1 removed that report; without it the final version fails. The next run showed soften writing q.p, bytes 2080 to 4160 of region b, over m.part tile 1, which starts at 4096, without being ordered after its send. Moving q.p and q.pb gave a pass; their separate shares were not isolated, and moving q.prod was unneeded.

The first try treated this overlap as a remaining risk and left it unordered: the write had waited for sent at 672, while the send raises it to 704.

In both passing versions the full counts awaited in turn(0) followed the cols copy; in the changed kernel they did not.

Read before the verdict: src/common/consts.py:1-70, src/schedule.py:1-80, src/sana/ln_in.py:1-30, src/common/ln_rows.py:1-60, src/sana/state.py:1-40, src/common/norm.py:1-40, src/common/pe.py:1-40, src/common/arena.py:1-60, src/qwenmoe/plan.py:1-70, src/mpt1b/plan.py:1-70.
